# Will this change to a Trainium2 kernel pass its check?

The kernel runs 3 model parts in a row (unet, mamba780, pythia1b) on the 8 cores of one Trainium2 chip. It is written with Tile and Bass and kept as a source tree under src/, which a build step joins into one file. The check builds it, runs it in the instruction-level simulator with the race detector on, and compares the outputs with a reference. The source before the change passes.

## The change

~~~diff
--- a/src/mamba/mix.py
+++ b/src/mamba/mix.py
@@ -3,7 +3,7 @@
 from src.mamba.plan import G_O
 ALU = mybir.AluOpType
 TURN, SUM = (2, 3), (6, 7, 2)
-def turn(k, s, m, soft):
+def turn(k, s, m, soft, faded, fades):
     nc, a = k.nc, k.arena
     T, V, uc, vd, dt, half = nc.tensor, nc.vector, a["ma.uc"], a["ma.vd"], a["ma.dt"], a.half(TURN[m % 2])
     s.act.hold(T, soft[m])
@@ -11,7 +11,9 @@
         s.dve.hold(T, s.values[0])
     for i in range(3):
         ins = T.transpose(out=half[:, 128 * i : 128 * i + 128], in_=uc[:, m, 128 * i : 128 * i + 128], identity=a["ident"][:, :])
-    s.pe.hold(V, s.pe.up(ins))
+    n = s.pe.up(ins)
+    fades(m)
+    s.pe.hold(V, n)
     heads = lambda ap: ap.rearrange("p i (h e) -> p i h e", e=64)
     step = dt[:, :, 2 * m : 2 * m + 2].unsqueeze(3).to_broadcast([128, 3, 2, 64])
     src = half[:, 0:POS].rearrange("p (i c) -> p i c", i=3)
--- a/src/mamba/prep.py
+++ b/src/mamba/prep.py
@@ -30,7 +30,7 @@
         for c in range(10):
             ins = T.transpose(out=a.half(RES)[:, 32 * c : 32 * c + 32], in_=y0[2][96:128, 128 * c : 128 * c + 128], identity=ident[96:128, 96:128])
         kept = s.pe.up(ins)
-        busy(k, s, 8)
+        busy(k, s, 14)
         s.pe.hold(A, turned)
         s.pe.hold(V, turned)
         for b in (0, 1, 2, 3, 4):
--- a/src/mamba/project.py
+++ b/src/mamba/project.py
@@ -1,6 +1,5 @@
 from concourse import mybir
 from src.common.tables import EXP, SILU, SOFTPLUS, preload
-from src.common.warm import busy
 from src.mamba import decay, mix, plan, prep
 from src.mamba.config import GET, IN, POS, PUT, VAL
 ALU = mybir.AluOpType
@@ -38,8 +37,7 @@
             s.dve.hold(A, mixed[m])
             soft[m] = s.act.up(A.activation(out=uc[:, m, :], in_=acc[:, m, :], func=ACT.Silu))
         def gates(m):
-            scale(sg[:, m, :])
-            s.dve.hold(A)
+            s.dve.hold(A, zs[m])
             gated[m] = s.act.up(A.activation(out=sg[:, m, :], in_=sg[:, m, :], func=ACT.Silu))
         def links():
             s.act.hold(T, soft[GET])
@@ -49,63 +47,67 @@
                 ins = T.matmul(out, lhsT=uc[:, PUT, 128 * i : 128 * i + 128], rhs=uc[:, GET, 128 * i : POS], start=True, stop=True)
             s.pe.hold(A, s.pe.up(ins))
             s.act.up(A.copy(out=link[:, 0:384], in_=b0[:, 0:384]))
-            s.act.hold(V, s.act.up(A.copy(out=link[:, 384:768], in_=b1[:, 0:384])))
+            s.act.up(A.copy(out=link[:, 384:768], in_=b1[:, 0:384]))
+            return s.act.n
         def fades(m):
             for head in (2 * m, 2 * m + 1):
                 faded[head] = s.dve.up(V.tensor_tensor(out=fade[:, head, :], in0=fade[:, head, :], in1=link[:, :], op=ALU.mult))
         def spread(m):
             for head in (2 * m, 2 * m + 1):
                 decay.spread(k, s, head, ready, spent)
-        gated, faded = {}, {}
+        gated, faded, zs = {}, {}, []
         preload(k, SOFTPLUS)
         projected = decay.project(k, s)
         matmuls(wu, 128 * PUT)
-        matmuls(wu, 128 * GET)
         ready = decay.steps(k, s, projected)
         preload(k, EXP)
         keep = prep.scale(k, s)
         split = decay.turn(k, s, decay.sums(k, s, ready))
+        matmuls(wu, 128 * GET)
         keep()
         scale(x[:, 0, :])
+        ready = split()
+        convolve(PUT, True)
         scale(x[:, 1, :])
-        ready = split()
-        for m, sooner in ((0, PUT), (1, GET)):
-            matmuls(wu, 128 * m)
-            convolve(sooner, True)
-            spread(m)
+        matmuls(wu, 0)
+        spread(0)
+        convolve(GET, True)
+        matmuls(wu, 128)
+        spread(1)
         convolve(0)
         matmuls(wu, 256)
+        s.pe.done(wu)
         spread(2)
         convolve(1)
-        convolve(2)
-        s.pe.done(wu)
         preload(k, SILU)
         soften(PUT)
         soften(GET)
+        matmuls(wz, 0)
+        linked = links()
         soften(0)
-        matmuls(wz, 0)
-        gates(0)
+        soften(1)
+        convolve(2)
         matmuls(wz, 128)
-        links()
-        fades(0)
-        mix.turn(k, s, 0, soft)
-        gates(1)
-        soften(1)
-        mix.heads(k, s, 0, faded)
+        scale(sg[:, 0, :])
+        zs.append(freed[-1])
+        s.act.hold(V, linked)
+        mix.turn(k, s, 0, soft, faded, fades)
+        soften(2)
+        scale(sg[:, 1, :])
+        zs.append(freed[-1])
         matmuls(wz, 256)
         s.pe.done(wz, h)
-        fades(1)
-        mix.turn(k, s, 1, soft)
-        mix.gate(k, s, 0, gated)
-        soften(2)
+        mix.heads(k, s, 0, faded)
+        mix.turn(k, s, 1, soft, faded, fades)
         mix.heads(k, s, 1, faded)
-        gates(2)
-        fades(2)
-        mix.turn(k, s, 2, soft)
-        mix.gate(k, s, 1, gated)
+        mix.turn(k, s, 2, soft, faded, fades)
+        scale(sg[:, 2, :])
+        zs.append(freed[-1])
+        for m in range(VAL):
+            gates(m)
         mix.heads(k, s, 2, faded)
-        busy(k, s, 6, PROJ[0])
-        mix.gate(k, s, 2, gated)
+        for m in range(VAL):
+            mix.gate(k, s, m, gated)
         s.pe.owns(a["ma.wdt"], a["ones"], a["ones32"], a["upto"], a["eye"], a["sel"], a["mask"], a["ident"])
         s.act.owns(col)
         s.dve.owns(a["ma.na"], a["ma.per"], a["ma.rs"], a["ma.skip"], a["eye"], R, x, link, col)
--- a/src/schedule.py
+++ b/src/schedule.py
@@ -58,13 +58,14 @@
     unet.attention(k)
     pythia_setup.turn_keys(k, 1)
     warm(k, "warm4", 6)
+    gate(a["un.mixalla"])
+    pythia_load.cache(k, ins)
     unet.finish(k)
     mamba_setup.vectors(k, 7)
     pythia_setup.vectors(k, 7)
     warm(k, "warm5", 9)
     gate(a["y0.3"])
     pythia_load.attention(k, ins, ("w_q", "w_k", "w_v"))
-    pythia_load.cache(k, ins)
     pythia_load.up(k, ins)
     pythia_load.attention(k, ins, ("w_o",))
     mamba.enter(k)
~~~

## Review

Nothing has been printed beyond the change itself, which reorders the Mamba projection, moves fades into mix.turn and moves the pythia_load.cache call earlier, behind a new gate. What does src/mamba/project.py look like before the change, and which waits do scale, convolve, soften and gates take?

~~~text
$ cat -n src/mamba/project.py | sed -n '1,80p'
1	from concourse import mybir
2	from src.common.tables import EXP, SILU, SOFTPLUS, preload
3	from src.common.warm import busy
4	from src.mamba import decay, mix, plan, prep
5	from src.mamba.config import GET, IN, POS, PUT, VAL
6	ALU = mybir.AluOpType
7	ACT = mybir.ActivationFunctionType
8	PROJ = (0, 1)
9	def run(k):
10	    nc, a = k.nc, k.arena
11	    T, A, V, col = nc.tensor, nc.scalar, nc.vector, a["ma.col"]
12	    h, wu, wz, R, x, acc, uc, sg, link, fade = (a["ma." + n] for n in ("h", "wu", "wz", "R", "x", "acc", "uc", "sg", "link", "fade"))
13	    with k.sections.open("ma.project") as s:
14	        banks, freed, mixed, soft, spent = [], [], {}, {}, []
15	        def matmuls(w, at):
16	            n = len(banks)
17	            bank = a.bank[PROJ[n % 2]]
18	            if n >= 2:
19	                s.dve.hold(T, freed[n - 2])
20	            for c in range(IN):
21	                ins = T.matmul(bank[:, 0:POS], lhsT=w[:, c, at : at + 128], rhs=h[:, c, :], start=c == 0, stop=c == IN - 1)
22	            banks.append((bank[:, 0:POS], s.pe.up(ins)))
23	        def scale(out):
24	            bank, n = banks[len(freed)]
25	            s.pe.hold(V, n)
26	            freed.append(s.dve.up(V.tensor_tensor(out=out, in0=bank, in1=R[:, :], op=ALU.mult)))
27	        def convolve(m, scaled=False):
28	            u, out, tap = x[:, len(mixed) % 2, :], acc[:, m, :], lambda j: col[:, plan.tap(m, j) : plan.tap(m, j) + 1]
29	            if not scaled:
30	                s.dve.hold(V, list(mixed.values())[-2])
31	                scale(u)
32	                s.dve.chain(V)
33	            s.dve.up(V.tensor_scalar(out=out, in0=u, scalar1=tap(3), scalar2=None, op0=ALU.mult))
34	            for back in (1, 2, 3):
35	                s.dve.chain(V)
36	                mixed[m] = s.dve.up(V.scalar_tensor_tensor(out=out[:, back:], in0=u[:, 0 : POS - back], scalar=tap(3 - back), in1=out[:, back:], op0=ALU.mult, op1=ALU.add))
37	        def soften(m):
38	            s.dve.hold(A, mixed[m])
39	            soft[m] = s.act.up(A.activation(out=uc[:, m, :], in_=acc[:, m, :], func=ACT.Silu))
40	        def gates(m):
41	            scale(sg[:, m, :])
42	            s.dve.hold(A)
43	            gated[m] = s.act.up(A.activation(out=sg[:, m, :], in_=sg[:, m, :], func=ACT.Silu))
44	        def links():
45	            s.act.hold(T, soft[GET])
46	            b0, b1 = a.bank[4], a.bank[5]
47	            s.act.hold(T, spent[-1])
48	            for i, out in enumerate((b0[:, 0:POS], b1[:, 0:256], b1[:, 256:384])):
49	                ins = T.matmul(out, lhsT=uc[:, PUT, 128 * i : 128 * i + 128], rhs=uc[:, GET, 128 * i : POS], start=True, stop=True)
50	            s.pe.hold(A, s.pe.up(ins))
51	            s.act.up(A.copy(out=link[:, 0:384], in_=b0[:, 0:384]))
52	            s.act.hold(V, s.act.up(A.copy(out=link[:, 384:768], in_=b1[:, 0:384])))
53	        def fades(m):
54	            for head in (2 * m, 2 * m + 1):
55	                faded[head] = s.dve.up(V.tensor_tensor(out=fade[:, head, :], in0=fade[:, head, :], in1=link[:, :], op=ALU.mult))
56	        def spread(m):
57	            for head in (2 * m, 2 * m + 1):
58	                decay.spread(k, s, head, ready, spent)
59	        gated, faded = {}, {}
60	        preload(k, SOFTPLUS)
61	        projected = decay.project(k, s)
62	        matmuls(wu, 128 * PUT)
63	        matmuls(wu, 128 * GET)
64	        ready = decay.steps(k, s, projected)
65	        preload(k, EXP)
66	        keep = prep.scale(k, s)
67	        split = decay.turn(k, s, decay.sums(k, s, ready))
68	        keep()
69	        scale(x[:, 0, :])
70	        scale(x[:, 1, :])
71	        ready = split()
72	        for m, sooner in ((0, PUT), (1, GET)):
73	            matmuls(wu, 128 * m)
74	            convolve(sooner, True)
75	            spread(m)
76	        convolve(0)
77	        matmuls(wu, 256)
78	        spread(2)
79	        convolve(1)
80	        convolve(2)
~~~

Only the change's own hunks have been printed of the mixing file, where turn now calls fades between the PE signal and the Vector hold. Which PSUM halves, tiles and semaphores do turn, heads and gate use in src/mamba/mix.py?

~~~text
$ cat -n src/mamba/mix.py | sed -n '1,80p'
1	from concourse import mybir
2	from src.mamba.config import POS, SEG, VAL
3	from src.mamba.plan import G_O
4	ALU = mybir.AluOpType
5	TURN, SUM = (2, 3), (6, 7, 2)
6	def turn(k, s, m, soft):
7	    nc, a = k.nc, k.arena
8	    T, V, uc, vd, dt, half = nc.tensor, nc.vector, a["ma.uc"], a["ma.vd"], a["ma.dt"], a.half(TURN[m % 2])
9	    s.act.hold(T, soft[m])
10	    if m == 2:
11	        s.dve.hold(T, s.values[0])
12	    for i in range(3):
13	        ins = T.transpose(out=half[:, 128 * i : 128 * i + 128], in_=uc[:, m, 128 * i : 128 * i + 128], identity=a["ident"][:, :])
14	    s.pe.hold(V, s.pe.up(ins))
15	    heads = lambda ap: ap.rearrange("p i (h e) -> p i h e", e=64)
16	    step = dt[:, :, 2 * m : 2 * m + 2].unsqueeze(3).to_broadcast([128, 3, 2, 64])
17	    src = half[:, 0:POS].rearrange("p (i c) -> p i c", i=3)
18	    s.values.append(s.dve.up(V.tensor_tensor(out=heads(vd[:, :, 128 * m : 128 * m + 128]), in0=heads(src), in1=step, op=ALU.mult)))
19	def heads(k, s, m, faded):
20	    a, T = k.arena, k.nc.tensor
21	    vd, fade = a["ma.vd"], a["ma.fade"]
22	    s.dve.hold(T, max(s.values[m], faded[2 * m + 1]))
23	    for b in (0, 1):
24	        head = 2 * m + b
25	        for i in range(3):
26	            out = a.bank[SUM[m]][64 * b : 64 * b + 64, 128 * i : POS]
27	            ins = T.matmul(out, lhsT=vd[:, i, 64 * head : 64 * head + 64], rhs=fade[:, head, SEG[i] : SEG[i + 1]], start=i == 0, stop=i == 2)
28	    s.sums.append(s.pe.up(ins))
29	def gate(k, s, m, gated):
30	    nc, a = k.nc, k.arena
31	    V, A = nc.vector, nc.scalar
32	    uc, sg, y, y2, yg, col = (a["ma." + n] for n in ("uc", "sg", "y", "y2", "yg", "col"))
33	    s.pe.hold(V, s.sums[m])
34	    s.dve.up(V.scalar_tensor_tensor(out=y2[:, m, :], in0=uc[:, m, :], scalar=a["ma.skip"][:, m : m + 1], in1=a.bank[SUM[m]][:, 0:POS], op0=ALU.mult, op1=ALU.add))
35	    s.dve.chain(V)
36	    s.act.hold(V, gated[m])
37	    n = s.dve.up(V.tensor_tensor(out=y[:, m, :], in0=y2[:, m, :], in1=sg[:, m, :], op=ALU.mult))
38	    s.dve.hold(A, n)
39	    if m < VAL - 1:
40	        s.act.up(A.activation(out=y2[:, m, :], in_=y[:, m, :], func=mybir.ActivationFunctionType.Square))
41	    else:
42	        s.dve.chain(V)
43	        s.dve.up(V.tensor_tensor(out=y2[:, m, :], in0=y[:, m, :], in1=y[:, m, :], op=ALU.mult))
44	    s.act.up(A.activation(out=yg[:, m, :], in_=y[:, m, :], func=mybir.ActivationFunctionType.Copy, scale=col[:, G_O + m : G_O + m + 1]))
~~~

The lines showed that scale waits on PE counts, that gates held Act on Vector's latest count, and that links waits on soft[GET] and spent[-1]. Which files define hold, up, chain and half under src?

~~~text
$ grep -rnE '^\s*(class|def) ' src/common
src/common/norm.py:4:def rsqrt(k, s, out, src, eps, scale=1.0):
src/common/norm.py:12:def rsqrt_act(k, s, out, src, scale):
src/common/warm.py:1:def warm(k, name, count, bank=7):
src/common/warm.py:4:def busy(k, s, count, bank=7):
src/common/kit.py:5:class Kit:
src/common/kit.py:6:    def __init__(self, tc):
src/common/arena.py:21:def bytes_of(shape, dtype):
src/common/arena.py:26:class Arena:
src/common/arena.py:27:    def __init__(self, nc):
src/common/arena.py:32:    def pack(self, zone, start, *rows):
src/common/arena.py:40:    def __getitem__(self, name):
src/common/arena.py:42:    def half(self, i):
src/common/stream.py:3:class Stream:
src/common/stream.py:4:    def __init__(self, tc):
src/common/stream.py:7:    def after(self, tensor):
src/common/stream.py:9:    def _begin(self):
src/common/stream.py:14:    def load(self, name, rows):
src/common/stream.py:21:    def group(self, name, rows, queue=None):
src/common/tables.py:3:def preload(k, name):
src/common/order.py:4:def views(tensors):
src/common/order.py:6:class Count:
src/common/order.py:7:    def __init__(self, tc, name):
src/common/order.py:9:    def up(self, ins, by=1):
src/common/order.py:13:    def hold(self, engine, n=None):
src/common/order.py:17:    def owns(self, *tensors):
src/common/order.py:19:    def done(self, *tensors):
src/common/order.py:21:    def chain(self, engine):
src/common/order.py:23:class Section:
src/common/order.py:24:    def __init__(self, counts):
src/common/order.py:29:    def all_own(self, *tensors):
src/common/order.py:33:class Sections:
src/common/order.py:34:    def __init__(self, tc):
src/common/order.py:38:    def open(self, name):
src/common/consts.py:24:def build(k):
src/common/consts.py:41:def scan(k):
src/common/columns.py:1:def turn(k, name, rows, count, cols, bank):
src/common/exchange.py:4:def gather(tc, *parts, stream=None):
src/common/exchange.py:10:def reduce_columns(tc, *parts, stream=None):
~~~

The grep named src/common/order.py for Count, hold, up, chain, owns and done. How does hold choose its value and which releases do done and owns make?

~~~text
$ cat -n src/common/order.py | sed -n '1,60p'
1	from contextlib import contextmanager
2	SETS = 6
3	LINES = ("pe", "act", "dve", "pool", "aux")
4	def views(tensors):
5	    return [t[:] for t in {t.name: t for t in tensors}.values()]
6	class Count:
7	    def __init__(self, tc, name):
8	        self.sem, self.n, self.tensors, self.early = tc.alloc_semaphore(name), 0, [], {}
9	    def up(self, ins, by=1):
10	        ins.then_inc(self.sem, by)
11	        self.n += by
12	        return self.n
13	    def hold(self, engine, n=None):
14	        n = self.n if n is None else n
15	        if n > 0:
16	            engine.wait_ge(self.sem, n)
17	    def owns(self, *tensors):
18	        self.tensors += tensors
19	    def done(self, *tensors):
20	        self.early.setdefault(self.n, []).extend(tensors)
21	    def chain(self, engine):
22	        self.hold(engine)
23	class Section:
24	    def __init__(self, counts):
25	        for c in counts:
26	            c.n, c.tensors, c.early = 0, [], {}
27	        self.pe, self.act, self.dve, self.pool, self.aux = counts
28	        self.rows, self.values, self.sums = [], [], []
29	    def all_own(self, *tensors):
30	        for c in (self.pe, self.act, self.dve, self.pool, self.aux):
31	            if c.n:
32	                c.owns(*tensors)
33	class Sections:
34	    def __init__(self, tc):
35	        self.tc, self.turn = tc, 0
36	        self.sets = [[Count(tc, f"{line}{i}") for line in LINES] for i in range(SETS)]
37	    @contextmanager
38	    def open(self, name):
39	        counts = self.sets[self.turn % SETS]
40	        self.turn += 1
41	        done, s, nc = {}, Section(counts), self.tc.nc
42	        with self.tc.tile_critical(name=name, done=done):
43	            yield s
44	            for c, engine in zip(counts, (nc.tensor, nc.scalar, nc.vector, nc.gpsimd)):
45	                if c.n in c.early and c.tensors:
46	                    c.hold(engine)
47	                    c.up(engine.nop())
48	            for c in counts:
49	                for n, tensors in sorted({**c.early, **({c.n: c.early.get(c.n, []) + c.tensors} if c.n else {})}.items()):
50	                    done[(c.sem, n)] = views(tensors)
~~~

The project lines called decay.project, decay.steps, decay.sums, decay.turn and decay.spread. Which PSUM banks and waits do these functions use in src/mamba/decay.py?

~~~text
$ cat -n src/mamba/decay.py | sed -n '1,80p'
1	from concourse import mybir
2	from src.mamba.config import IN, POS, SEG
3	ALU = mybir.AluOpType
4	ACT = mybir.ActivationFunctionType
5	DT, COL, ROW = 2, 3, 2
6	PAIRS = ((4, 5), (6, 7))
7	def project(k, s):
8	    a, T = k.arena, k.nc.tensor
9	    for i in range(3):
10	        for c in range(IN):
11	            ins = T.matmul(a.bank[DT][:, 6 * i : 6 * i + 6], lhsT=a["ma.h"][:, c, 128 * i : 128 * i + 128], rhs=a["ma.wdt"][:, c, :], start=c == 0, stop=c == IN - 1)
12	    return s.pe.up(ins)
13	def steps(k, s, projected):
14	    nc, a = k.nc, k.arena
15	    V, dt, dta = nc.vector, a["ma.dt"], a["ma.dta"]
16	    bank, flat = a.bank[DT], dt[:, :, :].rearrange("p i h -> p (i h)")
17	    s.pe.hold(V, projected)
18	    for i in range(3):
19	        s.dve.up(V.scalar_tensor_tensor(out=dt[:, i, :], in0=bank[:, 6 * i : 6 * i + 6], scalar=a["ma.rs"][:, i : i + 1], in1=a["ma.per"][:, 12:18], op0=ALU.mult, op1=ALU.add))
20	    s.dve.hold(nc.scalar)
21	    s.act.hold(V, s.act.up(nc.scalar.activation(out=flat, in_=flat, func=ACT.Softplus)))
22	    rate, d3 = a["ma.na"][:, :].unsqueeze(1).to_broadcast([128, 3, 6]), a["ma.d3"]
23	    s.dve.up(V.tensor_tensor(out=dta[:, :, :], in0=dt[:, :, :], in1=rate, op=ALU.mult))
24	    s.dve.chain(V)
25	    for term in range(3):
26	        ready = s.dve.up(V.tensor_copy(out=d3[:, :, 6 * term : 6 * term + 6], in_=dta[:, :, :]))
27	        s.dve.chain(V)
28	        if term < 2:
29	            s.dve.up(V.tensor_tensor(out=dta[:, :, :], in0=dta[:, :, :], in1=d3[:, :, 6 * term : 6 * term + 6], op=ALU.subtract))
30	            s.dve.chain(V)
31	    return ready
32	def sums(k, s, ready):
33	    nc, a = k.nc, k.arena
34	    T, V, d3, upto, nrun, col = nc.tensor, nc.vector, a["ma.d3"], a["upto"], a["ma.nrun"], a.bank[COL]
35	    s.dve.hold(T, ready)
36	    for i in range(3):
37	        for r in range(i + 1):
38	            for term in range(3):
39	                lhs = upto[:, :] if r == i else a["ones"][:, :]
40	                ins = T.matmul(col[:, 6 * i : 6 * i + 6], lhsT=lhs, rhs=d3[:, r, 6 * term : 6 * term + 6], start=r == 0 and term == 0, stop=r == i and term == 2)
41	    s.pe.hold(V, s.pe.up(ins))
42	    return s.dve.up(V.tensor_scalar_mul(nrun[:, :, :].rearrange("p i h -> p (i h)"), col[:, 0:18], -1.0))
43	def turn(k, s, ready):
44	    nc, a = k.nc, k.arena
45	    T, V, R3, row = nc.tensor, nc.vector, a["ma.R3"], a.bank[ROW]
46	    s.dve.hold(T, ready)
47	    for i in range(3):
48	        ins = T.transpose(out=row[0:6, 128 * i : 128 * i + 128], in_=a["ma.nrun"][:, i, :], identity=a["eye"][:, :])
49	    n = s.pe.up(ins)
50	    rest, lo, minus = a["ma.run"], a["ma.lo"], row[0:6, 0:POS]
51	    def split():
52	        s.pe.hold(V, n)
53	        s.dve.up(V.tensor_scalar_mul(R3[0:6, :], minus, -1.0))
54	        s.dve.chain(V)
55	        s.dve.up(V.scalar_tensor_tensor(out=rest[:, :], in0=minus, scalar=-1.0, in1=R3[0:6, :], op0=ALU.mult, op1=ALU.subtract))
56	        s.dve.chain(V)
57	        s.dve.up(V.tensor_copy(out=lo[:, :], in_=rest[:, :]))
58	        s.dve.chain(V)
59	        s.dve.up(V.tensor_copy(out=R3[32:38, :], in_=lo[:, :]))
60	        return s.dve.up(V.tensor_tensor(out=R3[64:70, :], in0=rest[:, :], in1=lo[:, :], op=ALU.subtract))
61	    return split
62	def spread(k, s, h, ready, spent):
63	    nc, a = k.nc, k.arena
64	    T, A, R3, sel = nc.tensor, nc.scalar, a["ma.R3"], a["sel"]
65	    s.dve.hold(T, ready)
66	    if h >= 2:
67	        s.act.hold(T, spent[h - 2])
68	    banks = [a.bank[b] for b in PAIRS[h % 2]]
69	    marks = []
70	    for i in range(3):
71	        n, out = POS - 128 * i, banks[0][:, 0:POS] if i == 0 else banks[1][:, 256 * (i - 1) : 256 * (i - 1) + POS - 128 * i]
72	        T.matmul(out, lhsT=sel[:, h, :], rhs=R3[:, 128 * i : POS], start=True, stop=False)
73	        ins = T.matmul(out[:, 0:128], lhsT=a["ident"][:, :], rhs=a["mask"][:, :], start=False, stop=True)
74	        if i != 1:
75	            marks.append(s.pe.up(ins))
76	    for i in range(3):
77	        s.pe.hold(A, marks[min(i, 1)])
78	        src = banks[0][:, 0:POS] if i == 0 else banks[1][:, 256 * (i - 1) : 256 * (i - 1) + POS - 128 * i]
79	        n = s.act.up(A.activation(out=a["ma.fade"][:, h, SEG[i] : SEG[i + 1]], in_=src, func=ACT.Exp, bias=a["ma.nrun"][:, i, h : h + 1], scale=1.0))
80	    spent.append(n)
~~~

The change raises one busy count in src/mamba/prep.py from 8 to 14. Which banks are used around that busy call?

~~~text
$ cat -n src/mamba/prep.py | sed -n '1,70p'
1	from concourse import mybir
2	from src.common.norm import rsqrt
3	from src.common.warm import busy
4	from src.mamba.config import CH, EPS, POS
5	from src.mamba.plan import G_A
6	ALU = mybir.AluOpType
7	ACT = mybir.ActivationFunctionType
8	RES, SCALE = 5, 6
9	CUT = 768
10	def run(k):
11	    nc, a = k.nc, k.arena
12	    T, A, V = nc.tensor, nc.scalar, nc.vector
13	    y0, h, ss, rs, junk, col, res, ident = [a[f"y0.{i}"] for i in range(3)], *(a["ma." + n] for n in ("h", "ss", "rs", "junk", "col", "res")), a["ident"]
14	    with k.sections.open("ma.prep") as s:
15	        def squares(i):
16	            s.act.chain(A)
17	            s.act.up(A.activation(out=junk[:, 0:CUT], in_=y0[i][:, 0:CUT], func=ACT.Square, accum_out=ss[:, i, 0:1]))
18	            s.act.chain(A)
19	            s.act.up(A.activation(out=junk[:, 0:256], in_=y0[i][:, 0:256], func=ACT.Square, accum_out=ss[:, i, 1:2]))
20	            x = y0[i][:, CUT:1280]
21	            s.dve.chain(V)
22	            s.dve.up(V.scalar_tensor_tensor(out=junk[:, CUT:1280], in0=x, scalar=1.0, in1=x, op0=ALU.mult, op1=ALU.mult, accum_out=ss[:, i, 2:3]))
23	        for i in range(3):
24	            for c in range(10):
25	                at = 384 * (c % 2) + 128 * i
26	                ins = T.transpose(out=a.half(c // 2)[:, at : at + 128], in_=y0[i][:, 128 * c : 128 * c + 128], identity=ident[:, :])
27	            turned = s.pe.up(ins)
28	            if i < 2:
29	                squares(i)
30	        for c in range(10):
31	            ins = T.transpose(out=a.half(RES)[:, 32 * c : 32 * c + 32], in_=y0[2][96:128, 128 * c : 128 * c + 128], identity=ident[96:128, 96:128])
32	        kept = s.pe.up(ins)
33	        busy(k, s, 8)
34	        s.pe.hold(A, turned)
35	        s.pe.hold(V, turned)
36	        for b in (0, 1, 2, 3, 4):
37	            for c in (2 * b, 2 * b + 1):
38	                src = a.half(b)[:, 384 * (c % 2) : 384 * (c % 2) + POS]
39	                for t in (c, c + 10) if c < 2 else (c,):
40	                    gain = col[:, G_A + t : G_A + t + 1]
41	                    if b in (0, 2, 3):
42	                        s.dve.up(V.tensor_scalar(out=h[:, t, :], in0=src, scalar1=gain, scalar2=None, op0=ALU.mult))
43	                    else:
44	                        s.act.up(A.activation(out=h[:, t, :], in_=src, func=ACT.Copy, scale=gain))
45	        s.act.done(h)
46	        s.dve.done(h)
47	        squares(2)
48	        s.act.hold(V)
49	        s.dve.chain(V)
50	        s.dve.up(V.tensor_reduce(out=rs[:, :], in_=ss[:, :, :], axis=mybir.AxisListType.X, op=ALU.add))
51	        s.dve.hold(nc.gpsimd)
52	        rsqrt(k, s, rs[:, :], rs[:, :], EPS, 1.0 / CH)
53	        s.pool.done(rs)
54	        s.pe.hold(V, kept)
55	        tail = a.half(RES)[:, 0:320].rearrange("p (c t) -> p c t", t=32)
56	        s.dve.up(V.tensor_copy(out=res[:, 0:10, :], in_=tail[:, :, 8:32]))
57	        s.dve.up(V.tensor_copy(out=res[:, 10:12, :], in_=tail[:, 0:2, 8:32]))
58	        s.dve.owns(res, junk, ss)
59	        for c in (s.pe, s.act, s.dve):
60	            c.owns(*y0, *a.bank[0:6])
61	        s.pe.owns(ident)
62	        s.act.owns(col, junk, ss)
63	        s.dve.owns(col)
64	def scale(k, s):
65	    nc, a = k.nc, k.arena
66	    V, T, dg, rs = nc.vector, nc.tensor, a["ma.dg"], a["ma.rs"]
67	    for i in range(3):
68	        n = s.dve.up(V.tensor_scalar(out=dg[:, i, :], in0=a["eye"][:, :], scalar1=rs[:, i : i + 1], scalar2=None, op0=ALU.mult))
69	    s.dve.hold(T, n)
70	    for i in range(3):
~~~

The lines showed that busy precedes the bank reads. The grep placed warm and busy in src/common/warm.py. Which bank and PE count does busy use, and does it end with an increment?

~~~text
$ cat -n src/common/warm.py | sed -n '1,20p'
1	def warm(k, name, count, bank=7):
2	    with k.sections.open(name) as s:
3	        busy(k, s, count, bank)
4	def busy(k, s, count, bank=7):
5	    a, T = k.arena, k.nc.tensor
6	    for _ in range(count):
7	        ins = T.matmul(a.bank[bank][:, :], lhsT=a["ident"][:, :], rhs=a["blank"][:, :], start=True, stop=True)
8	    s.pe.up(ins)
9	    s.pe.owns(a["ident"], a["blank"], a.bank[bank])
~~~

The busy lines showed bank 7 as the default and a PE increment and ownership of ident, blank and the bank at the end. The read of x[:, 1, :] by convolve(GET) without a dve wait is an open hazard. The lines showed that convolve with scaled true takes no dve wait before its first read of u. Does a page in docs say whether accesses of one engine are ordered without a semaphore?

~~~text
$ grep -rnE 'same.engine|[Rr]ace.?detect|in.order|pipelin' docs
(library or docs, not printed)
~~~

The grep pointed to docs/trainium-docs/engines/02-vector-engine.md lines 313 to 354, where the stall after a Vector instruction is said not to make a read after a write on that engine safe, from cases measured on trn2 in its default relaxed ordering mode in which one Vector instruction directly followed another without a semaphore. What does that page say of a Vector read right behind a Vector write?

~~~text
$ cat -n docs/trainium-docs/engines/02-vector-engine.md | sed -n '311,365p'
(library or docs, not printed)
~~~

The Vector page says the stall is no data fence. The read of x[:, 1, :] stays unguarded in src/mamba/project.py. Does the check report that pair?

## Verdict

1. The change reorders src/mamba/project.py, moves fades into mix.turn, raises busy in prep.py and moves the pythia_load.cache load.
2. Projection: before, scale(x[:, 0, :]) and scale(x[:, 1, :]) ran ahead of split(), whose s.dve.chain (decay.py lines 54, 56, 58) made Vector wait for both. convolve with scaled=True skips its own chain (project.py lines 29-32). Now split() and convolve(PUT, True) precede scale(x[:, 1, :]); matmuls and spread add holds for Tensor and Act. convolve(GET, True) then reads x[:, 1, :] at line 33 with no Vector wait on that write. The Vector page says the stall is no data fence. This weighs most: likely a reported read after write.
3. PSUM: matmuls wait on freed[n - 2]; links waits on spent[-1], ahead of heads on banks 6 and 7; turn(2) waits on values[0] and heads(2) on values[2] for bank 2. Closed.
4. Fades: Vector holds linked, an Act count after the exponentials; heads waits on max(values, faded). The gates wait on zs[m]. Closed.
5. Busy writes bank 7; run in prep.py otherwise uses banks 0-5. Closed.
6. Tile's ordering of the early gate was not fully read and stays open, weighed low.

Forecast: data race.

## The check

~~~text
tile_stack_unet_mamba780_pythia1b.py: 43 modules, 1760 lines
E   concourse.bass_interp.WorkerRaceCondition: Worker process crashed during simulation: 1 (exit code 1), 2 (exit code 1), 3 (exit code 1), 4 (exit code 1), 5 (exit code 1), 6 (exit code 1), 7 (exit code 1), 8 (exit code 1)
E   Worker 1 raised bass_rust.RaceCondition: Single-core race (core 0)
E   READ(timed_kernel/ma_x_212) without proper synchronization with prior op WRITE(timed_kernel/ma_x_212) which is DVE instruction #169, but this READ is only synchronized with DVE instructions through #167.
E   Prior Instruction I-1957 : DVE TensorTensor wait:S[pe2]>=8 out=[dt.float32@timed_kernel/ma_x_212_set+384:[[768, 128], [1, 384]]] in=[dt.float32@bank1_set:[[512, 128], [1, 384]], dt.float32@timed_kernel/ma_R_211_set:[[384, 128], [1, 384]]] op=AluOpType.mult  update:S[dve2]++1 layer=timed_kernel
E   Current Instruction I-1997 : DVE TensorScalarPtr out=[dt.float32@timed_kernel/ma_acc_213_set+1536:[[1920, 128], [1, 384]]] in=[dt.float32@timed_kernel/ma_x_212_set+384:[[768, 128], [1, 384]], dt.float32@timed_kernel/ma_col_204_set+34:[[35, 128], [1, 1]]] op0=AluOpType.mult reverse0=False op1=AluOpType.bypass reverse1=False apply_transpose=False is_tensor_scalar_addr=False is_scalar_tensor_tensor=False is_tensor_tensor_scan=False negate_second_output=False  update:S[dve2]++1 layer=timed_kernel
E   Prior WRITE AP: PhysicalAccessPattern(ap=[[768, 128], [1, 384]], offset=384, dtype=dt.float32, dynamic_ap_info=None, memref='timed_kernel/ma_x_212', memsetref='timed_kernel/ma_x_212_set', shape_register=None, bass_ap=None)
E   Current READ AP: PhysicalAccessPattern(ap=[[768, 128], [1, 384]], offset=384, dtype=dt.float32, dynamic_ap_info=None, memref='timed_kernel/ma_x_212', memsetref='timed_kernel/ma_x_212_set', shape_register=None, bass_ap=None)
E   Shadow view of prior WRITE:1295
E   Shadow view of current READ:1295
E   Prior Instruction Traceback:
E     File "test_sim_stack_unet_mamba780_pythia1b.py", line 1161, in test_tile_stack_unet_mamba780_pythia1b
E       _rtest()
E     File "test_sim_stack_unet_mamba780_pythia1b.py", line 867, in test_tile_stack_unet_mamba780_pythia1b
E       _ret = tile_stack_unet_mamba780_pythia1b_kernel(tc, ins, outs)
E     File "src/main.py:16, in tile_stack_unet_mamba780_pythia1b_kernel
E       schedule__run(tc, ins, outs)
E     File "src/schedule.py:72, in schedule__run
E       mamba_layer__body(k)
E     File "src/mamba/layer.py:9, in mamba_layer__body
E       mamba_project__run(k)
E     File "src/mamba/project.py:71, in mamba_project__run
E       scale(x[:, 1, :])
E     File "src/mamba/project.py:25, in scale
E       freed.append(s.dve.up(V.tensor_tensor(out=out, in0=bank, in1=R[:, :], op=mamba_project__ALU.mult)))
E   Current Instruction Traceback:
E     File "test_sim_stack_unet_mamba780_pythia1b.py", line 1161, in test_tile_stack_unet_mamba780_pythia1b
E       _rtest()
E     File "test_sim_stack_unet_mamba780_pythia1b.py", line 867, in test_tile_stack_unet_mamba780_pythia1b
E       _ret = tile_stack_unet_mamba780_pythia1b_kernel(tc, ins, outs)
E     File "src/main.py:16, in tile_stack_unet_mamba780_pythia1b_kernel
E       schedule__run(tc, ins, outs)
E     File "src/schedule.py:72, in schedule__run
E       mamba_layer__body(k)
E     File "src/mamba/layer.py:9, in mamba_layer__body
E       mamba_project__run(k)
E     File "src/mamba/project.py:74, in mamba_project__run
E       convolve(mamba_config__GET, True)
E     File "src/mamba/project.py:32, in convolve
E       s.dve.up(V.tensor_scalar(out=out, in0=u, scalar1=tap(3), scalar2=None, op0=mamba_project__ALU.mult))
E   caused by RuntimeError: in instruction I-1997: OpDebugInfo(OpDebugInfoData { op_name: None, tensorizer_id: None, filename: Some("tile_stack_unet_mamba780_pythia1b.py"), lineno: Some(537), bass_funcname: Some("mamba_project__run.<locals>.convolve"), kernel_name: Some("test_tile_stack_unet_mamba780_pythia1b:timed_kernel"), 
E   (The other workers' errors are in this exception's `raised`, and on stderr.)
1 failed
~~~

## Finding the cause

The check reported the unguarded read: DVE write #169 of x at offset 384 by scale at line 71, read by convolve at line 32 with DVE known through #167. How do lines 24 to 80 of the changed file stand, and where does a Vector wait fit?

~~~text
$ cat -n src/mamba/project.py | sed -n '24,80p'
24	            s.pe.hold(V, n)
25	            freed.append(s.dve.up(V.tensor_tensor(out=out, in0=bank, in1=R[:, :], op=ALU.mult)))
26	        def convolve(m, scaled=False):
27	            u, out, tap = x[:, len(mixed) % 2, :], acc[:, m, :], lambda j: col[:, plan.tap(m, j) : plan.tap(m, j) + 1]
28	            if not scaled:
29	                s.dve.hold(V, list(mixed.values())[-2])
30	                scale(u)
31	                s.dve.chain(V)
32	            s.dve.up(V.tensor_scalar(out=out, in0=u, scalar1=tap(3), scalar2=None, op0=ALU.mult))
33	            for back in (1, 2, 3):
34	                s.dve.chain(V)
35	                mixed[m] = s.dve.up(V.scalar_tensor_tensor(out=out[:, back:], in0=u[:, 0 : POS - back], scalar=tap(3 - back), in1=out[:, back:], op0=ALU.mult, op1=ALU.add))
36	        def soften(m):
37	            s.dve.hold(A, mixed[m])
38	            soft[m] = s.act.up(A.activation(out=uc[:, m, :], in_=acc[:, m, :], func=ACT.Silu))
39	        def gates(m):
40	            s.dve.hold(A, zs[m])
41	            gated[m] = s.act.up(A.activation(out=sg[:, m, :], in_=sg[:, m, :], func=ACT.Silu))
42	        def links():
43	            s.act.hold(T, soft[GET])
44	            b0, b1 = a.bank[4], a.bank[5]
45	            s.act.hold(T, spent[-1])
46	            for i, out in enumerate((b0[:, 0:POS], b1[:, 0:256], b1[:, 256:384])):
47	                ins = T.matmul(out, lhsT=uc[:, PUT, 128 * i : 128 * i + 128], rhs=uc[:, GET, 128 * i : POS], start=True, stop=True)
48	            s.pe.hold(A, s.pe.up(ins))
49	            s.act.up(A.copy(out=link[:, 0:384], in_=b0[:, 0:384]))
50	            s.act.up(A.copy(out=link[:, 384:768], in_=b1[:, 0:384]))
51	            return s.act.n
52	        def fades(m):
53	            for head in (2 * m, 2 * m + 1):
54	                faded[head] = s.dve.up(V.tensor_tensor(out=fade[:, head, :], in0=fade[:, head, :], in1=link[:, :], op=ALU.mult))
55	        def spread(m):
56	            for head in (2 * m, 2 * m + 1):
57	                decay.spread(k, s, head, ready, spent)
58	        gated, faded, zs = {}, {}, []
59	        preload(k, SOFTPLUS)
60	        projected = decay.project(k, s)
61	        matmuls(wu, 128 * PUT)
62	        ready = decay.steps(k, s, projected)
63	        preload(k, EXP)
64	        keep = prep.scale(k, s)
65	        split = decay.turn(k, s, decay.sums(k, s, ready))
66	        matmuls(wu, 128 * GET)
67	        keep()
68	        scale(x[:, 0, :])
69	        ready = split()
70	        convolve(PUT, True)
71	        scale(x[:, 1, :])
72	        matmuls(wu, 0)
73	        spread(0)
74	        convolve(GET, True)
75	        matmuls(wu, 128)
76	        spread(1)
77	        convolve(0)
78	        matmuls(wu, 256)
79	        s.pe.done(wu)
80	        spread(2)
~~~

Lines 71 to 74 show scale of x[:, 1, :], then matmuls and spread, then convolve(GET, True), whose branch at lines 28 to 31 leaves the chain out. Does one Vector wait in front of line 74 clear the check?

The message names a READ of ma_x by DVE TensorScalarPtr I-1997 without order after DVE TensorTensor #169, a WRITE at offset 384, the second slot of x. The write is scale(x[:, 1, :]) at src/mamba/project.py line 71; the read is convolve(GET, True), line 74, through line 32. With scaled true, lines 28 to 31 skip s.dve.chain(V), and matmuls and spread between them put waits on Tensor and Act. Vector's last wait on its own count, at line 34 inside convolve(PUT, True), covers DVE through #167. Before the change both scales stood ahead of split(), whose chains covered them; the change moved scale(x[:, 1, :]) behind split() and convolve(PUT, True), so that no Vector wait follows it before the read.

~~~diff
--- a/src/mamba/project.py
+++ b/src/mamba/project.py
@@ -71,6 +71,7 @@
         scale(x[:, 1, :])
         matmuls(wu, 0)
         spread(0)
+        s.dve.chain(V)
         convolve(GET, True)
         matmuls(wu, 128)
         spread(1)
~~~

The read in convolve(GET, True) then follows the write of x[:, 1, :] on Vector's own semaphore, with the new order kept. The wait is for an earlier Vector instruction. The check likely passes; the moved pythia_load.cache load is the least examined part that remains.

~~~text
tile_stack_unet_mamba780_pythia1b.py: 43 modules, 1761 lines
Relative error of output 0 in the simulator: 3.511e-03
Relative error of output 1 in the simulator: 5.477e-03
Relative error of output 2 in the simulator: 5.969e-03
1 passed
~~~

## Why

In src/mamba/project.py the change moved scale(x[:, 1, :]) behind split() and convolve(PUT, True). With scaled true, convolve skips the s.dve.chain(V) in front of its first read, and the matmuls and spread calls in between put their waits on Tensor and Act. Vector therefore read the second slot of ma.x in convolve(GET, True) while synchronized with DVE instructions through #167; the write was #169, and the race detector raised RaceCondition. The run with s.dve.chain(V) added in front of convolve(GET, True), and nothing else altered, passed.

In these runs that read failed where no Vector wait on the dve count stood between it and the write, and held where one did: split()'s chains, among others, in the source before the change, the added chain in the version that passed.

Read before the verdict: src/mamba/project.py:1-80, src/mamba/mix.py:1-80, src/common/order.py:1-60, src/mamba/decay.py:1-80, src/mamba/prep.py:1-70, src/common/warm.py:1-20, docs/trainium-docs/engines/02-vector-engine.md:311-365.
